# Will this change to a Trainium2 kernel pass its check?

The kernel runs 3 model parts in a row (loftr, wavlm, wan) on the 8 cores of one Trainium2 chip. It is written with Tile and Bass and kept as a source tree under src/, which a build step joins into one file. The check builds it, runs it in the instruction-level simulator with the race detector on, and compares the outputs with a reference. The source before the change passes.

## The change

~~~diff
--- a/src/common/exchange.py
+++ b/src/common/exchange.py
@@ -1,7 +1,7 @@
 ALL = [list(range(8))]
 GATHER, SCATTER, ROWS = "R p f -> S p R f", "R p S f -> S p R f", "R (S p) f -> S (R p) f"
-def _sends(tc, pairs, **how):
-    with tc.collective(replica_groups=ALL, shared_outs=[dst for dst, _ in pairs], sems=len(pairs)) as cc:
+def _sends(tc, pairs, stream=None, **how):
+    with tc.collective(replica_groups=ALL, shared_outs=[dst for dst, _ in pairs], sems=len(pairs), stream=stream) as cc:
         incs = [cc.remote_dma_broadcast_einops(dst, src, remote_sem=got, **how) for got, (dst, src) in zip(cc.sems, pairs)]
         for got, inc, (dst, _) in zip(cc.sems, incs, pairs):
             cc.wait_inc(got, inc, acquire=[dst])
@@ -13,5 +13,5 @@
     pool = tc.nc.gpsimd
     gate = pool.keepalive_nop([pool.lower_ap(after)])
     with tc.issue_after(gate.ins):
-        gather(tc, (dst, src), pattern=pattern)
+        _sends(tc, [(dst, src)], stream="quiet", repeat=pattern)
 
--- a/src/schedule.py
+++ b/src/schedule.py
@@ -30,77 +30,76 @@
     y0_all = nc.dram_tensor("y0_all", [8, 80, 768], BF16)
     y1_all = nc.dram_tensor("y1_all", [8, 64, 768], BF16)
     loftr.opening(h, s, k, l, ins)
-    with s.block(h, "stream_loftr"):
-        loftr_front.later_loads(s, l, ins, ("o", "mup"))
+    with s.block(h, "stream_loftr", small=s.late):
+        wan_loads.mem_rows(s, n, ins)
+        wan_loads.cross_columns(s, n, ins)
+        wan_loads.bias_rows(s.late, nc.sync, n, ins)
+        loftr_front.later_loads(s, l, ins, ("o",))
     wavlm.zeros(h, k, w)
     exchange.scatter(tc, (l["l_got"][:, :], l["l_send"][:, :]), pattern=exchange.ROWS)
     loftr.inside(h, k, l)
+    wan.mem_columns(h, k, n)
     with h.section("small_wavlm", [s.late]):
         wavlm_loads.small_loads(h, s.late, nc.scalar, k, w, ins)
     loftr.prefix(h, k, l)
     exchange.scatter(tc, (l["l_pab"][:, :], l["l_pre"][:, :]), pattern=exchange.ROWS)
+    wan.cross_project(h, k, n)
     with h.section("small_wan", [s.late]):
         wan_loads.vector_rows(h, s.late, nc.scalar, k["rows2"], ins)
     with s.block(h, "stream_wavlm", gate=l["l_pab"]):
-        loftr_front.later_loads(s, l, ins, ("mdown",))
+        loftr_front.later_loads(s, l, ins, ("mup", "mdown"))
         wavlm_loads.loads(s, w, ins)
         wan_loads.slot_columns(h, s, n, ins)
+    exchange.quiet_gather(
+        tc, n["n_kv2g"][:, :, :, :, :].rearrange("p t a r c -> p (t a) r c"), flat(n["n_kvs2"], "p t a c -> p (t a) c"),
+        "R p j c -> S p j R c", l["l_pab"][:, :])
     loftr.closing(h, k, l)
     wavlm.vector_table(h, k, w)
     wan.cond(h, k, n)
     wavlm.project(h, s, k, w, l["l_y"], l["l_y"][:, :, 0:NA])
     exchange.gather(tc, (flat(w["w_kg"]), flat3(w["w_ks"])), (w["w_vg"][:, :, :], w["w_vs"][:, :]))
     loftr.rows_out(h, k, l)
-    wan.keep_warm(h, k, 14)
+    wan.cross_keys(h, k, n)
+    wan.keep_warm(h, k, 8)
     wavlm.attention(h, s, k, w, l["l_y"], l["l_y"][:, :, 0:NA])
     with s.block(h, "stream_mod", gate=w["w_vg"], small=s.late):
-        wan_loads.mem_rows(s, n, ins)
-        wavlm_loads.ffn_loads(s, w, ins)
         wan_loads.mod_columns(s, n, ins, 0)
         wan_loads.mod_columns(s, n, ins, 1)
+        wavlm_loads.ffn_loads(s, w, ins)
         wan_loads.late_small(h, s.late, nc.sync, n, ins)
     exchange.gather(tc, *((flat(w[f"w_xg{c}"]), flat3(w[f"w_nb{c}"])) for c in range(2)))
-    wan.mem_columns(h, k, n)
     wan.modulation(h, k, n)
     exchange.gather(tc, (n["n_modg"][:, :].rearrange("p (r c) -> p r c", r=8), n["n_msend"][:, :]))
     exchange.quiet_gather(tc, y0_all[:, :, :], l["l_ynat"][:, :], "R p f -> S R p f", w["w_xg1"][:, :, :, :])
     with s.block(h, "stream_cross", gate=w["w_xg1"]):
-        wan_loads.cross_columns(s, n, ins)
-        wan_loads.square(s, n, ins, "cq", range(0, 1))
+        wan_loads.square(s, n, ins, "cq", range(0, 3))
     wavlm.feed_forward(h, k, w)
     exchange.scatter(tc, *((flat(w[f"w_parts{c}"]), flat(w[f"w_part{c}"])) for c in range(2)))
     wan.spread(h, k, n)
     wan.fold(h, n, range(0, 6))
-    wan.cross_project(h, k, n)
+    wan.keep_warm(h, k, 8)
     with s.block(h, "stream_o", gate=w["w_parts1"]):
-        wan_loads.square(s, n, ins, "cq", range(1, 3))
-        wan_loads.square(s, n, ins, "o", range(0, 1))
+        wan_loads.square(s, n, ins, "o", range(0, 3))
     wavlm.finish(h, k, w)
-    exchange.quiet_gather(
-        tc, n["n_kv2g"][:, :, :, :, :].rearrange("p t a r c -> p (t a) r c"), flat(n["n_kvs2"], "p t a c -> p (t a) c"),
-        "R p j c -> S p j R c", w["w_parts1"][:, :, :, :])
     wan.input_norm(h, k, n, w)
     exchange.gather(tc, (flat(n["n_ng"]), flat3(n["n_wn"])))
     wan.rope_tables(h, k, n)
     with s.block(h, "stream_cq", gate=n["n_ng"]):
         wan_loads.square(s, n, ins, "cq", range(3, 4))
-        wan_loads.square(s, n, ins, "o", range(1, 3))
+        wan_loads.square(s, n, ins, "o", range(3, 4))
+        wan_loads.square(s, n, ins, "co", range(0, 1))
     wan.keep_warm(h, k, 8)
     wan.queries_keys(h, k, n)
     exchange.gather(tc, (n["n_sg"][:, :], n["n_srow"][:, :]), pattern="R p f -> S (R p) f")
     wan.values_rope(h, k, n)
     wan.keep_warm(h, k, 6, bank=5)
     with s.block(h, "stream_co", gate=n["n_sg"]):
-        wan_loads.square(s, n, ins, "o", range(3, 4))
-        wan_loads.square(s, n, ins, "co", range(0, 2))
+        wan_loads.square(s, n, ins, "co", range(1, 4))
     wan.self_attention(h, k, n)
     exchange.scatter(tc, (flat(n["n_recv"]), flat(n["n_send"])))
-    wan.cross_keys(h, k, n)
-    wan.keep_warm(h, k, 8)
+    wan.keep_warm(h, k, 10)
     wan.zeros(h, n)
     wavlm.rows_out(h, k, w)
-    with s.block(h, "stream_last", gate=n["n_recv"]):
-        wan_loads.square(s, n, ins, "co", range(2, 4))
     wan.token_stages(h, k, n, w)
     with s.block(h, "stream_ffn"):
         wan_loads.feed_forward(s, n, ins)
--- a/src/wan/loads.py
+++ b/src/wan/loads.py
@@ -42,15 +42,17 @@
 def feed_forward(s, t, ins):
     s.load(t["n_wup"][:, :, :], weight_view(ins["wan_w_up"]), t["n_wup"])
     s.load(t["n_wdown"][:, :, :], ins["wan_w_down"].rearrange("(k p) n -> p k n", p=112), t["n_wdown"])
+def bias_rows(lane, engine, t, ins):
+    for i, name in enumerate(("b_ck", "b_cv")):
+        lane.up(engine.dma_start(out=t["n_bckv"][0:1, i * 192 : i * 192 + 192], in_=ins["wan_" + name].unsqueeze(0)), 16)
+    lane.holds(t["n_bckv"])
 def late_small(h, lane, engine, t, ins):
     for i, name in enumerate(("b_o", "b_cq", "b_co", "b_down")):
         lane.up(engine.dma_start(out=t["n_bias"][:, i, :], in_=ins["wan_" + name].rearrange("(n p) -> n p", p=128)), 16)
-    for i, name in enumerate(("b_ck", "b_cv")):
-        lane.up(engine.dma_start(out=t["n_bckv"][0:1, i * 192 : i * 192 + 192], in_=ins["wan_" + name].unsqueeze(0)), 16)
     half = h.me(engine) % 2
     for i, name in enumerate(("cos", "sin")):
         src = ins["wan_" + name].rearrange("(a p) d -> p a d", p=128)
         lane.up(engine.dma_start(out=t["n_csn"][:, i * 6 : i * 6 + 4, :], in_=src), 16)
         lane.up(engine.dma_start(out=t["n_csn"][:, i * 6 + 4 : i * 6 + 6, :], in_=src[:, bass.ds(half * 2, 2), :]), 16)
-    lane.holds(t["n_bias"], t["n_bckv"], t["n_csn"])
+    lane.holds(t["n_bias"], t["n_csn"])
 
--- a/src/wan/plan.py
+++ b/src/wan/plan.py
@@ -9,16 +9,16 @@
     *((f"n_hg{c}", [128, 8, 3, 64], BF16, "W1", 36864 + 3072 * c) for c in range(4)),
     *((f"n_part{c}", [128, 8, 3, 64], BF16, "W1", 49152 + 3072 * c) for c in range(4)),
     *((f"n_parts{c}", [128, 8, 3, 64], BF16, "W1", 61440 + 3072 * c) for c in range(4)),
-    ("n_raw", [128, 12, 3, 256], BF16, "WM", 0),
+    ("n_raw", [128, 12, 3, 256], BF16, "W1", 0),
     ("n_wckv", [128, 12, 384], BF16, "WM", 18432),
     ("n_wf", [128, 6, 6, 128], BF16, "WF", 0),
-    ("n_mem", [128, 2, 1536], BF16, "W1", 18432),
-    ("n_memT", [128, 12, 256], BF16, "W1", 24576),
-    ("n_junk", [128, 1536], BF16, "W2", 27648),
+    ("n_mem", [128, 2, 1536], BF16, "W2", 36864),
+    ("n_memT", [128, 12, 256], BF16, "W2", 27648),
+    ("n_junk", [128, 1536], BF16, "W1", 66048),
     ("n_junk32", [128, 2, 3, 128], F32, "W2", 30720),
-    ("n_kvs2", [128, 2, 2, 192], BF16, "AC", 23744),
-    ("n_kv2g", [128, 2, 2, 8, 192], BF16, "AC", 0),
-    ("n_k2T", [128, 12, 256], BF16, "AC", 12288),
+    ("n_kvs2", [128, 2, 2, 192], BF16, "AC", 31232),
+    ("n_kv2g", [128, 2, 2, 8, 192], BF16, "WM", 0),
+    ("n_k2T", [128, 12, 256], BF16, "WM", 12288),
     ("n_modg", [128, 72], F32, "CK", 15456),
     ("n_mods", [128, 72], F32, "CK", 15744),
     ("n_sc", [128, 12], BF16, "CK", 16032),
@@ -29,20 +29,20 @@
     ("n_gg", [128, 12], F32, "CK", 16224),
     ("n_r2", [128, 2], F32, "CK", 16288),
     ("n_bias", [12, 4, 128], BF16, "CK", 7264),
-    ("n_bckv", [1, 384], BF16, "CK", 8544),
+    ("n_bckv", [1, 384], BF16, "CK", 5152),
     ("n_wn", [128, 6, 64], BF16, "AC", 29888),
     ("n_ng", [128, 8, 6, 64], BF16, "W2", 18432),
     ("n_csn", [128, 12, 64], BF16, "W1", 64512),
     ("n_dup", [128, 12, 128], BF16, "W2", 24576),
     ("n_cs", [128, 2, 768], BF16, "WM", 24576),
-    ("n_kq", [128, 1792], BF16, "WM", 0),
-    ("n_rot", [128, 1792], BF16, "WM", 3584),
-    ("n_sqr", [128, 2, 512], BF16, "WM", 7168),
-    ("n_t1", [128, 2, 512], BF16, "WM", 9216),
+    ("n_kq", [128, 1792], BF16, "AC", 0),
+    ("n_rot", [128, 1792], BF16, "AC", 3584),
+    ("n_sqr", [128, 2, 512], BF16, "AC", 7168),
+    ("n_t1", [128, 2, 512], BF16, "AC", 9216),
     ("n_t2", [128, 2, 512], BF16, "AC", 33472),
-    ("n_rk", [128, 512], F32, "WM", 11264),
-    ("n_p", [128, 3, 512], BF16, "WM", 13312),
-    ("n_v", [128, 4, 256], BF16, "WM", 16384),
+    ("n_rk", [128, 512], F32, "AC", 11264),
+    ("n_p", [128, 3, 512], BF16, "AC", 13312),
+    ("n_v", [128, 4, 256], BF16, "AC", 16384),
     ("n_pT", [128, 4, 768], BF16, "WM", 18432),
     ("n_srow", [1, 1024], BF16, "AC", 25280),
     ("n_sg", [8, 1024], BF16, "AC", 31424),
@@ -56,18 +56,18 @@
     ("n_x2b", [128, 12, 64], BF16, "W2", 39936),
     ("n_x3", [128, 12, 64], F32, "W2", 41472),
     ("n_x3b", [128, 12, 64], BF16, "W2", 44544),
-    ("n_q2p", [128, 6, 4, 64], BF16, "WM", 0),
-    ("n_p2", [128, 6, 256], BF16, "WM", 3072),
-    ("n_pT2", [128, 12, 128], BF16, "WM", 6144),
-    ("n_cmix", [128, 12, 64], BF16, "WM", 9216),
-    ("n_c", [128, 12, 64], F32, "WM", 10752),
-    ("n_sq", [128, 12, 64], BF16, "WM", 13824),
-    ("n_n", [128, 12, 64], BF16, "WM", 15360),
-    *((f"n_h3{c}", [128, 3, 64], BF16, "WM", 16896 + 384 * c) for c in range(4)),
+    ("n_q2p", [128, 6, 4, 64], BF16, "AC", 0),
+    ("n_p2", [128, 6, 256], BF16, "AC", 3072),
+    ("n_pT2", [128, 12, 128], BF16, "AC", 6144),
+    ("n_cmix", [128, 12, 64], BF16, "AC", 9216),
+    ("n_c", [128, 12, 64], F32, "AC", 10752),
+    ("n_sq", [128, 12, 64], BF16, "AC", 13824),
+    ("n_n", [128, 12, 64], BF16, "AC", 15360),
+    *((f"n_h3{c}", [128, 3, 64], BF16, "AC", 16896 + 384 * c) for c in range(4)),
     ("n_rs", [128, 64], F32, "AC", 22528),
     ("n_hid", [112, 5, 512], BF16, "WM", 18432),
-    ("n_y", [128, 12, 64], BF16, "WM", 0),
-    ("n_ynat", [128, 768], BF16, "WM", 3072),
-    ("n_yall", [128, 8, 768], BF16, "AC", 0),
+    ("n_y", [128, 12, 64], BF16, "AC", 0),
+    ("n_ynat", [128, 768], BF16, "AC", 3072),
+    ("n_yall", [128, 8, 768], BF16, "WM", 0),
 ]
 
~~~

## Review

Nothing has been printed yet except the change itself, which moves tiles between the regions WM, AC, W1 and W2, moves n_kvs2 within AC and n_bckv within CK, and places the kv2 gather earlier. What does the present src/schedule.py hold, in order, up to line 80?

~~~text
$ cat -n src/schedule.py | sed -n '1,80p'
1	from src.common import consts, exchange
2	from src.common.arena import Arena, BF16
3	from src.common.lanes import Hands, Lane
4	from src.common.stream import Stream
5	from src.loftr import front as loftr_front
6	from src.loftr import layer as loftr
7	from src.loftr import plan as loftr_plan
8	from src.loftr.config import NA, NB
9	from src.wan import layer as wan
10	from src.wan import loads as wan_loads
11	from src.wan import plan as wan_plan
12	from src.wavlm import layer as wavlm
13	from src.wavlm import plan as wavlm_plan
14	from src.wavlm import qkv as wavlm_loads
15	def flat(t, pattern="p a b c -> p a (b c)"):
16	    return t[:, :, :, :].rearrange(pattern)
17	def flat3(t):
18	    return t[:, :, :].rearrange("p a b -> p (a b)")
19	def run(tc, ins, outs):
20	    nc = tc.nc
21	    arena = Arena(nc)
22	    h = Hands(tc)
23	    s = Stream(tc)
24	    s.small, s.rows, s.late, s.v = (Lane(tc, None, n) for n in ("small", "rows", "late", "v"))
25	    k = arena.plan(consts.ROWS)
26	    l, w, n = arena.plan(loftr_plan.ROWS), arena.plan(wavlm_plan.ROWS), arena.plan(wan_plan.ROWS)
27	    ins = {name: v[:] for name, v in ins.items()}
28	    ins["table"] = nc.inline_tensor(consts.table_data(), name="table_in")[:, :]
29	    ins["percore"] = nc.inline_tensor(consts.per_core_data().reshape(8 * 128, consts.PER_CORE), name="percore_in")[:, :]
30	    y0_all = nc.dram_tensor("y0_all", [8, 80, 768], BF16)
31	    y1_all = nc.dram_tensor("y1_all", [8, 64, 768], BF16)
32	    loftr.opening(h, s, k, l, ins)
33	    with s.block(h, "stream_loftr"):
34	        loftr_front.later_loads(s, l, ins, ("o", "mup"))
35	    wavlm.zeros(h, k, w)
36	    exchange.scatter(tc, (l["l_got"][:, :], l["l_send"][:, :]), pattern=exchange.ROWS)
37	    loftr.inside(h, k, l)
38	    with h.section("small_wavlm", [s.late]):
39	        wavlm_loads.small_loads(h, s.late, nc.scalar, k, w, ins)
40	    loftr.prefix(h, k, l)
41	    exchange.scatter(tc, (l["l_pab"][:, :], l["l_pre"][:, :]), pattern=exchange.ROWS)
42	    with h.section("small_wan", [s.late]):
43	        wan_loads.vector_rows(h, s.late, nc.scalar, k["rows2"], ins)
44	    with s.block(h, "stream_wavlm", gate=l["l_pab"]):
45	        loftr_front.later_loads(s, l, ins, ("mdown",))
46	        wavlm_loads.loads(s, w, ins)
47	        wan_loads.slot_columns(h, s, n, ins)
48	    loftr.closing(h, k, l)
49	    wavlm.vector_table(h, k, w)
50	    wan.cond(h, k, n)
51	    wavlm.project(h, s, k, w, l["l_y"], l["l_y"][:, :, 0:NA])
52	    exchange.gather(tc, (flat(w["w_kg"]), flat3(w["w_ks"])), (w["w_vg"][:, :, :], w["w_vs"][:, :]))
53	    loftr.rows_out(h, k, l)
54	    wan.keep_warm(h, k, 14)
55	    wavlm.attention(h, s, k, w, l["l_y"], l["l_y"][:, :, 0:NA])
56	    with s.block(h, "stream_mod", gate=w["w_vg"], small=s.late):
57	        wan_loads.mem_rows(s, n, ins)
58	        wavlm_loads.ffn_loads(s, w, ins)
59	        wan_loads.mod_columns(s, n, ins, 0)
60	        wan_loads.mod_columns(s, n, ins, 1)
61	        wan_loads.late_small(h, s.late, nc.sync, n, ins)
62	    exchange.gather(tc, *((flat(w[f"w_xg{c}"]), flat3(w[f"w_nb{c}"])) for c in range(2)))
63	    wan.mem_columns(h, k, n)
64	    wan.modulation(h, k, n)
65	    exchange.gather(tc, (n["n_modg"][:, :].rearrange("p (r c) -> p r c", r=8), n["n_msend"][:, :]))
66	    exchange.quiet_gather(tc, y0_all[:, :, :], l["l_ynat"][:, :], "R p f -> S R p f", w["w_xg1"][:, :, :, :])
67	    with s.block(h, "stream_cross", gate=w["w_xg1"]):
68	        wan_loads.cross_columns(s, n, ins)
69	        wan_loads.square(s, n, ins, "cq", range(0, 1))
70	    wavlm.feed_forward(h, k, w)
71	    exchange.scatter(tc, *((flat(w[f"w_parts{c}"]), flat(w[f"w_part{c}"])) for c in range(2)))
72	    wan.spread(h, k, n)
73	    wan.fold(h, n, range(0, 6))
74	    wan.cross_project(h, k, n)
75	    with s.block(h, "stream_o", gate=w["w_parts1"]):
76	        wan_loads.square(s, n, ins, "cq", range(1, 3))
77	        wan_loads.square(s, n, ins, "o", range(0, 1))
78	    wavlm.finish(h, k, w)
79	    exchange.quiet_gather(
80	        tc, n["n_kv2g"][:, :, :, :, :].rearrange("p t a r c -> p (t a) r c"), flat(n["n_kvs2"], "p t a c -> p (t a) c"),
~~~

The schedule up to line 80 is printed and the rest is not. Which tiles of src/loftr/plan.py lie in AC, WM, W1, W2 and CK, and at which offsets?

~~~text
$ cat -n src/loftr/plan.py | sed -n '1,37p'
1	from src.common.arena import BF16, F32
2	ROWS = [
3	    ("l_wk", [128, 6, 768], BF16, "W1", 0),
4	    ("l_wv", [128, 6, 768], BF16, "W1", 9216),
5	    ("l_wq", [128, 6, 768], BF16, "W1", 18432),
6	    ("l_wo", [128, 6, 768], BF16, "W1", 27648),
7	    ("l_wup", [128, 6, 1536], BF16, "W1", 36864),
8	    ("l_wdown", [128, 12, 768], BF16, "W1", 55296),
9	    ("l_bias", [12, 5, 128], BF16, "CK", 7264),
10	    ("l_bv", [1, 768], BF16, "CK", 8544),
11	    ("l_vrows", [128, 128], BF16, "CK", 10080),
12	    ("l_xrow", [80, 768], BF16, "AC", 1856),
13	    ("l_xT", [128, 6, 80], BF16, "AC", 3392),
14	    ("l_c", [128, 6, 80], F32, "AC", 4352),
15	    ("l_sq", [128, 6, 80], BF16, "AC", 6272),
16	    ("l_rs", [128, 80], F32, "AC", 7232),
17	    ("l_n", [128, 6, 80], BF16, "AC", 7552),
18	    ("l_h", [128, 6, 80], BF16, "AC", 8512),
19	    ("l_kT", [128, 6, 80], BF16, "AC", 9472),
20	    ("l_e1", [128, 480], F32, "AC", 10432),
21	    ("l_e2", [128, 480], F32, "AC", 12352),
22	    ("l_qbd", [128, 6, 2, 80], BF16, "AC", 14272),
23	    ("l_v1", [80, 12, 65], BF16, "AC", 16192),
24	    ("l_knat", [80, 768], BF16, "AC", 17760),
25	    ("l_send", [128, 780], BF16, "AC", 19296),
26	    ("l_got", [128, 780], BF16, "AC", 26496),
27	    ("l_pre", [128, 780], BF16, "AC", 28064),
28	    ("l_pab", [128, 780], BF16, "AC", 29632),
29	    ("l_sm", [80, 12, 80], BF16, "AC", 33344),
30	    ("l_x1", [128, 6, 80], F32, "AC", 36864),
31	    ("l_mix", [80, 768], BF16, "AC", 10432),
32	    ("l_mixT", [128, 6, 80], BF16, "AC", 12352),
33	    ("l_x1b", [128, 6, 80], BF16, "AC", 17760),
34	    ("l_hid", [128, 12, 80], BF16, "AC", 20864),
35	    ("l_y", [128, 6, 80], BF16, "AC", 22784),
36	    ("l_ynat", [80, 768], BF16, "AC", 23744),
37	]
~~~

The change moves n_raw, n_mem, n_memT, n_kvs2 and n_bckv in the wan plan. Which tiles of src/wavlm/plan.py lie in the same regions, and at which offsets?

~~~text
$ cat -n src/wavlm/plan.py | sed -n '1,38p'
1	from src.common.arena import BF16, F32
2	ROWS = [
3	    ("w_wk", [128, 6, 768], BF16, "W2", 0),
4	    ("w_wv", [128, 6, 768], BF16, "W2", 9216),
5	    ("w_wq", [128, 6, 768], BF16, "W2", 18432),
6	    ("w_wo", [128, 6, 768], BF16, "W2", 27648),
7	    ("w_wup", [128, 6, 384], BF16, "W2", 36864),
8	    ("w_wdown", [128, 3, 768], BF16, "W2", 41472),
9	    ("w_bias", [6, 5, 128], BF16, "CK", 10336),
10	    ("w_bv", [1, 768], BF16, "CK", 11616),
11	    ("w_mixT", [128, 6, 64], BF16, "CK", 13152),
12	    ("w_vs", [64, 768], BF16, "CK", 13920),
13	    ("w_pos", [128, 6, 256], BF16, "WF", 0),
14	    ("w_qbd", [128, 6, 2, 64], BF16, "WF", 3072),
15	    ("w_vn", [128, 2, 768], BF16, "WF", 4608),
16	    ("w_vg", [64, 8, 768], BF16, "AC", 0),
17	    ("w_kg", [128, 8, 6, 64], BF16, "AC", 12288),
18	    ("w_ks", [128, 6, 64], BF16, "AC", 18432),
19	    ("w_neg", [128, 6], F32, "AC", 19200),
20	    ("w_sum", [128, 6], F32, "AC", 19232),
21	    ("w_x1", [128, 6, 64], F32, "AC", 19456),
22	    ("w_x1b", [128, 6, 64], BF16, "AC", 20992),
23	    ("w_rs", [128, 64], F32, "AC", 21760),
24	    ("w_sq", [128, 6, 64], BF16, "AC", 22016),
25	    ("w_p", [128, 6, 256], BF16, "AC", 25280),
26	    ("w_pT", [128, 12, 128], BF16, "AC", 28352),
27	    ("w_c", [128, 6, 64], F32, "AC", 31424),
28	    ("w_n", [128, 6, 64], F32, "AC", 32960),
29	    *((f"w_nb{c}", [128, 3, 64], BF16, "AC", 34496 + 384 * c) for c in range(2)),
30	    ("w_hid", [128, 3, 512], BF16, "AC", 35264),
31	    *((f"w_xg{c}", [128, 8, 3, 64], BF16, "W2", 3072 * c) for c in range(2)),
32	    *((f"w_part{c}", [128, 8, 3, 64], BF16, "W2", 6144 + 3072 * c) for c in range(2)),
33	    *((f"w_parts{c}", [128, 8, 3, 64], BF16, "W2", 12288 + 3072 * c) for c in range(2)),
34	    ("w_x2", [128, 6, 64], F32, "AC", 25280),
35	    ("w_x2b", [128, 6, 64], BF16, "AC", 26816),
36	    ("w_y", [128, 6, 64], BF16, "AC", 27584),
37	    ("w_ynat", [64, 768], BF16, "AC", 28352),
38	]
~~~

The diff printed parts of the wan plan but not its whole. Which tiles does src/wan/plan.py hold beside the moved ones, and at which offsets?

~~~text
$ cat -n src/wan/plan.py | sed -n '1,72p'
1	from src.common.arena import BF16, F32
2	ROWS = [
3	    ("n_wmod", [128, 12, 1152], BF16, "W1", 36864),
4	    *((f"n_wo{q}", [128, 3, 1536], BF16, "W1", 9216 * q) for q in range(4)),
5	    *((f"n_wcq{q}", [128, 3, 1536], BF16, "W1", 36864 + 9216 * q) for q in range(4)),
6	    *((f"n_wco{q}", [128, 3, 1536], BF16, "W2", 9216 * q) for q in range(4)),
7	    ("n_wup", [128, 12, 560], BF16, "W1", 0),
8	    ("n_wdown", [112, 5, 1536], BF16, "W1", 13440),
9	    *((f"n_hg{c}", [128, 8, 3, 64], BF16, "W1", 36864 + 3072 * c) for c in range(4)),
10	    *((f"n_part{c}", [128, 8, 3, 64], BF16, "W1", 49152 + 3072 * c) for c in range(4)),
11	    *((f"n_parts{c}", [128, 8, 3, 64], BF16, "W1", 61440 + 3072 * c) for c in range(4)),
12	    ("n_raw", [128, 12, 3, 256], BF16, "WM", 0),
13	    ("n_wckv", [128, 12, 384], BF16, "WM", 18432),
14	    ("n_wf", [128, 6, 6, 128], BF16, "WF", 0),
15	    ("n_mem", [128, 2, 1536], BF16, "W1", 18432),
16	    ("n_memT", [128, 12, 256], BF16, "W1", 24576),
17	    ("n_junk", [128, 1536], BF16, "W2", 27648),
18	    ("n_junk32", [128, 2, 3, 128], F32, "W2", 30720),
19	    ("n_kvs2", [128, 2, 2, 192], BF16, "AC", 23744),
20	    ("n_kv2g", [128, 2, 2, 8, 192], BF16, "AC", 0),
21	    ("n_k2T", [128, 12, 256], BF16, "AC", 12288),
22	    ("n_modg", [128, 72], F32, "CK", 15456),
23	    ("n_mods", [128, 72], F32, "CK", 15744),
24	    ("n_sc", [128, 12], BF16, "CK", 16032),
25	    ("n_mod0", [128, 12], BF16, "CK", 16064),
26	    ("n_bslot", [128, 8], F32, "CK", 16096),
27	    ("n_btmp", [128, 6], F32, "CK", 16320),
28	    ("n_msend", [128, 9], F32, "CK", 16160),
29	    ("n_gg", [128, 12], F32, "CK", 16224),
30	    ("n_r2", [128, 2], F32, "CK", 16288),
31	    ("n_bias", [12, 4, 128], BF16, "CK", 7264),
32	    ("n_bckv", [1, 384], BF16, "CK", 8544),
33	    ("n_wn", [128, 6, 64], BF16, "AC", 29888),
34	    ("n_ng", [128, 8, 6, 64], BF16, "W2", 18432),
35	    ("n_csn", [128, 12, 64], BF16, "W1", 64512),
36	    ("n_dup", [128, 12, 128], BF16, "W2", 24576),
37	    ("n_cs", [128, 2, 768], BF16, "WM", 24576),
38	    ("n_kq", [128, 1792], BF16, "WM", 0),
39	    ("n_rot", [128, 1792], BF16, "WM", 3584),
40	    ("n_sqr", [128, 2, 512], BF16, "WM", 7168),
41	    ("n_t1", [128, 2, 512], BF16, "WM", 9216),
42	    ("n_t2", [128, 2, 512], BF16, "AC", 33472),
43	    ("n_rk", [128, 512], F32, "WM", 11264),
44	    ("n_p", [128, 3, 512], BF16, "WM", 13312),
45	    ("n_v", [128, 4, 256], BF16, "WM", 16384),
46	    ("n_pT", [128, 4, 768], BF16, "WM", 18432),
47	    ("n_srow", [1, 1024], BF16, "AC", 25280),
48	    ("n_sg", [8, 1024], BF16, "AC", 31424),
49	    ("n_neg", [128, 6], F32, "AC", 23296),
50	    ("n_tot", [128, 6], F32, "AC", 23328),
51	    ("n_rq", [128, 6], F32, "AC", 23360),
52	    ("n_send", [128, 8, 2, 64], BF16, "AC", 18432),
53	    ("n_recv", [128, 8, 2, 64], BF16, "AC", 20480),
54	    ("n_mixB", [128, 4, 64], BF16, "AC", 22784),
55	    ("n_x2", [128, 12, 64], F32, "W2", 36864),
56	    ("n_x2b", [128, 12, 64], BF16, "W2", 39936),
57	    ("n_x3", [128, 12, 64], F32, "W2", 41472),
58	    ("n_x3b", [128, 12, 64], BF16, "W2", 44544),
59	    ("n_q2p", [128, 6, 4, 64], BF16, "WM", 0),
60	    ("n_p2", [128, 6, 256], BF16, "WM", 3072),
61	    ("n_pT2", [128, 12, 128], BF16, "WM", 6144),
62	    ("n_cmix", [128, 12, 64], BF16, "WM", 9216),
63	    ("n_c", [128, 12, 64], F32, "WM", 10752),
64	    ("n_sq", [128, 12, 64], BF16, "WM", 13824),
65	    ("n_n", [128, 12, 64], BF16, "WM", 15360),
66	    *((f"n_h3{c}", [128, 3, 64], BF16, "WM", 16896 + 384 * c) for c in range(4)),
67	    ("n_rs", [128, 64], F32, "AC", 22528),
68	    ("n_hid", [112, 5, 512], BF16, "WM", 18432),
69	    ("n_y", [128, 12, 64], BF16, "WM", 0),
70	    ("n_ynat", [128, 768], BF16, "WM", 3072),
71	    ("n_yall", [128, 8, 768], BF16, "AC", 0),
72	]
~~~

Lines 79-80 put the old kv2 gather after wavlm.finish. Candidate hazards: shared bytes of n_raw, n_memT, n_junk, n_kvs2, n_bckv and the kv2g family; small lane counts; the early quiet gather. How is quiet_gather gated?

~~~text
$ cat -n src/common/exchange.py | sed -n '1,16p'
1	ALL = [list(range(8))]
2	GATHER, SCATTER, ROWS = "R p f -> S p R f", "R p S f -> S p R f", "R (S p) f -> S (R p) f"
3	def _sends(tc, pairs, **how):
4	    with tc.collective(replica_groups=ALL, shared_outs=[dst for dst, _ in pairs], sems=len(pairs)) as cc:
5	        incs = [cc.remote_dma_broadcast_einops(dst, src, remote_sem=got, **how) for got, (dst, src) in zip(cc.sems, pairs)]
6	        for got, inc, (dst, _) in zip(cc.sems, incs, pairs):
7	            cc.wait_inc(got, inc, acquire=[dst])
8	def gather(tc, *pairs, pattern=GATHER):
9	    _sends(tc, pairs, repeat=pattern)
10	def scatter(tc, *pairs, pattern=SCATTER):
11	    _sends(tc, pairs, rearrange=pattern)
12	def quiet_gather(tc, dst, src, pattern, after):
13	    pool = tc.nc.gpsimd
14	    gate = pool.keepalive_nop([pool.lower_ap(after)])
15	    with tc.issue_after(gate.ins):
16	        gather(tc, (dst, src), pattern=pattern)
~~~

n_bckv moves to CK 5152 and spans 768 bytes, so it ends at 5920. Which constants of src/common/consts.py lie in CK around 5152 to 5920?

~~~text
$ cat -n src/common/consts.py | sed -n '1,67p'
1	import numpy as np
2	from concourse import mybir
3	from src.common.arena import BF16, F32
4	ALU = mybir.AluOpType
5	TOKENS = 80
6	IDENT, FLIP, SWAP, EARLIER, EVERY, CAUSAL, TABLE = 0, 128, 256, 384, 512, 640, 720
7	HALF, PER_CORE = 0, 8
8	ROWS = [
9	    ("ident", [128, 128], BF16, "CK", 0),
10	    ("flip", [128, 128], BF16, "CK", 256),
11	    ("swap", [128, 128], BF16, "CK", 512),
12	    ("ones", [128, 128], BF16, "CK", 768),
13	    ("causal", [80, 80], BF16, "CK", 1024),
14	    ("pick80", [12, 12, 80], BF16, "CK", 1184),
15	    ("pick64", [12, 12, 64], BF16, "CK", 3104),
16	    ("earlier", [128, 128], BF16, "CK", 4640),
17	    ("every", [128, 128], BF16, "CK", 4896),
18	    ("percore", [128, PER_CORE], F32, "CK", 6688),
19	    ("cols", [128, 4], BF16, "CK", 16128),
20	    ("vecs", [128, 24], F32, "CK", 6752),
21	    ("vecs2", [128, 104], F32, "CK", 6848),
22	    ("rows2", [128, 128], BF16, "WF", 7680),
23	    ("eye", [128, 128], F32, "AC", 0),
24	    ("table", [128, TABLE - 128], F32, "AC", 20864),
25	]
26	def table_data():
27	    t = np.zeros((128, TABLE), np.float32)
28	    eye = np.eye(128, dtype=np.float32)
29	    t[:, IDENT : IDENT + 128] = eye
30	    half = np.fliplr(np.eye(64, dtype=np.float32))
31	    t[0:64, FLIP : FLIP + 64] = half
32	    t[64:128, FLIP + 64 : FLIP + 128] = half
33	    for i in range(64):
34	        t[2 * i + 1, SWAP + 2 * i] = -1.0
35	        t[2 * i, SWAP + 2 * i + 1] = 1.0
36	    same = np.tile(np.eye(16, dtype=np.float32), (8, 8))
37	    before = np.kron(np.triu(np.ones((8, 8), np.float32), 1), np.ones((16, 16), np.float32))
38	    t[:, EARLIER : EARLIER + 128] = same * before
39	    t[:, EVERY : EVERY + 128] = same
40	    for r in range(80):
41	        for c in range(80):
42	            t[r, CAUSAL + c] = float(r <= c and (c < 64 or r >= 64))
43	    return t
44	def per_core_data():
45	    t = np.zeros((8, 128, PER_CORE), np.float32)
46	    for core in range(8):
47	        t[core, :, HALF + core % 2] = 1.0
48	    return t
49	def first(h, k):
50	    h.nc.vector.tensor_copy(k["ident"][:, :], k["eye"][:, :])
51	    return h.dve.up(h.nc.vector.memset(k["ones"][:, :], 1.0))
52	def selectors(h, k):
53	    e, eye = h.nc.gpsimd, k["eye"]
54	    def pick(name, n):
55	        return h.pool.up(e.tensor_copy(k[name][:, :, :], eye[0:12, 0:12].unsqueeze(2).to_broadcast([12, 12, n])))
56	    first = pick("pick80", 80)
57	    pick("pick64", 64)
58	    return first
59	def rest(h, k):
60	    e, t = h.nc.gpsimd, k["table"]
61	    e.tensor_copy(k["causal"][:, :], t[0:80, CAUSAL - 128 : CAUSAL - 48])
62	    e.memset(k["cols"][:, 0:1], 1.0)
63	    e.memset(k["cols"][:, 1:2], 0.5)
64	    e.tensor_copy(k["cols"][:, 2:4], k["percore"][:, HALF : HALF + 2])
65	    for name, at in (("earlier", EARLIER), ("every", EVERY), ("flip", FLIP), ("swap", SWAP)):
66	        ins = e.tensor_copy(k[name][:, :], t[:, at - 128 : at])
67	    h.pool.up(ins)
~~~

src/loftr/plan.py places l_wk and l_wv at W1 0 to 18432, where n_raw now goes. When do src/loftr/layer.py stages read those weights and which tiles do their sections hold?

~~~text
$ cat -n src/loftr/layer.py | sed -n '1,67p'
1	from src.common import consts, vectors
2	from src.common.warm import warm
3	from src.common.lanes import GELU, LN_EXP
4	from src.loftr import attend, close, front
5	def _names(t, *names):
6	    return [t["l_" + n] for n in names]
7	def opening(h, s, k, t, ins):
8	    nc = h.nc
9	    with h.section("loftr_front", [*s.ring, s.small, s.rows]):
10	        nc.gpsimd.memset(t["l_qbd"][:, :, :, :], 0.0)
11	        zeroed = h.pool.up(nc.gpsimd.memset(t["l_v1"][:, :, :], 1.0))
12	        front.loads(h, s, k, t, ins)
13	        h.table(LN_EXP)
14	        h.dve.wait(*s.at["eye"])
15	        h.pe.wait(h.dve, consts.first(h, k))
16	        x = front.tokens_in(h, s, k, t)
17	        h.pool.wait(*s.at["eye"])
18	        picks = consts.selectors(h, k)
19	        for name in ("table", "percore"):
20	            h.pool.wait(*s.at[name])
21	        consts.rest(h, k)
22	        h.pe.wait(s.rows, s.rows.n)
23	        vectors.turn(h, k["vecs"], t["l_vrows"], 0, 12, k["ident"], h.bank[7])
24	        have = front.first_norm(h, k, t, x)
25	        h.pe.wait(h.pool, picks)
26	        h.act.wait(h.pool, zeroed)
27	        h.dve.wait(h.pool, zeroed)
28	        kT, v1 = front.keys_values(h, s, k, t, have)
29	        front.states(h, k, t, kT, v1)
30	        used = [*h.bank[0:6], h.bank[7]]
31	        h.pe.holds(*_names(t, "xrow", "kT", "knat", "v1", "h", "wk", "wv", "bias", "bv", "vrows"), *used)
32	        h.pe.holds(*(k[n] for n in ("ident", "ones", "pick80")))
33	        h.dve.holds(*_names(t, "xT", "c", "sq", "rs", "n", "h", "kT", "e1", "v1", "send"), *used)
34	        h.dve.holds(*(k[n] for n in ("ident", "ones", "vecs")))
35	        h.act.holds(*_names(t, "c", "sq", "e1", "v1", "knat", "send", "n", "h"), k["vecs"], *used)
36	        h.pool.holds(t["l_qbd"], *(k[n] for n in ("flip", "swap", "causal", "pick80", "pick64", "earlier", "every", "percore", "cols", "table", "eye")))
37	def inside(h, k, t):
38	    with h.section("loftr_inside"):
39	        attend.inside(h, k, t, front.queries(h, k, t))
40	        vectors.turn(h, k["vecs"], t["l_vrows"], 12, 24, k["ident"], h.bank[7])
41	        warm(h, k, h.bank[3], 4)
42	        h.pe.holds(*_names(t, "kT", "qbd", "vrows", "wq", "h", "bias"), k["ident"], k["pick80"], *h.bank[3:8])
43	        h.act.holds(t["l_e2"])
44	        h.dve.holds(*_names(t, "sm", "e2", "qbd"), k["causal"], k["vecs"], *h.bank[4:8])
45	def prefix(h, k, t):
46	    with h.section("loftr_prefix"):
47	        attend.before(h, k, t)
48	        warm(h, k, h.bank[7], 10)
49	        h.pe.holds(t["l_got"], k["earlier"], k["every"], k["ident"], *h.bank[0:2], h.bank[7])
50	        h.act.holds(t["l_pre"], h.bank[0])
51	        h.dve.holds(t["l_pre"], h.bank[1])
52	def closing(h, k, t):
53	    with h.section("loftr_close"):
54	        mixed = attend.mix(h, k, t)
55	        x1, x1b = close.project(h, k, t, mixed)
56	        have = close.second_norm(h, k, t, x1b)
57	        h.table(GELU)
58	        y = close.feed_forward(h, k, t, have)
59	        h.pe.holds(*_names(t, "sm", "v1", "qbd", "pab", "mix", "mixT", "x1b", "sq", "h", "hid", "wo", "wup", "wdown", "bias"), *h.bank)
60	        h.pe.holds(*(k[n] for n in ("ident", "ones", "pick80")))
61	        h.dve.holds(*_names(t, "rs", "mix", "x1", "xT", "c", "sq", "n", "h", "y"), k["vecs"], *h.bank)
62	        h.act.holds(*_names(t, "mixT", "x1", "x1b", "c", "sq", "hid", "n", "h"), k["vecs"], *h.bank)
63	def rows_out(h, k, t):
64	    with h.section("loftr_rows"):
65	        close.token_major(h, k, t)
66	        h.pe.holds(t["l_y"], k["ident"], h.bank[1])
67	        h.act.holds(t["l_ynat"], h.bank[1])
~~~

CK 5152 to 6688 is free by consts.py lines 17-18. The change passes stream="quiet" to tc.collective. Where in the Tile files is collective defined?

~~~text
$ grep -rnE 'def collective|def tile_critical|def issue_after|class .*[Cc]ollective|def wait_inc|def keepalive_nop|def remote_dma_broadcast_einops|SETS_IN_TURN' lib/concourse
(library or docs, not printed)
~~~

The library pages may state what a collective stream is and how collectives are ordered among themselves. Which pages describe tc.collective and shared_outs by name?

~~~text
$ grep -rnE 'shared_outs|tc\.collective|tile_critical|tc\.issue_after' docs
(library or docs, not printed)
~~~

The docs grep placed critical sections in 02-tile.md from line 118. How does a section with done handle its semaphores, and what do engines wait for on entry?

~~~text
$ cat -n docs/trainium-docs/programming-models/02-tile.md | sed -n '116,185p'
(library or docs, not printed)
~~~

The grep placed TileCollectiveContext at tile.py line 603. What does its description say on streams, shared outputs, and the order in which each core must issue the sends and waits?

~~~text
$ cat -n lib/concourse/tile.py | sed -n '603,682p'
(library or docs, not printed)
~~~

By tile.py lines 603-682, a collective in a different stream on the same groups uses barrier semaphores and a token of its own; its order against the others comes only from a ring slot or kept semaphore that both take, and from DMA queues in common. The plan moves tiles that later squares overwrite. Which stage bodies in src/wan still read n_raw and n_ng, and where do table switches stand?

~~~text
$ grep -rnE 'n_raw"|n_ng"|h\.table\(|s\.at\[|n_mixB"|n_recv"|n_n"|n_h3|n_ynat"|n_yall"|n_y"\]' src
src/wan/tokens.py:24:    recv = t["n_recv"]
src/wan/tokens.py:26:    mixB = dve.up(nc.vector.tensor_tensor(t["n_mixB"][:, :, :], pairs[:, :, 0, 1, :], pairs[:, :, 1, 1, :], ALU.add))
src/wan/tokens.py:29:        return t["n_mixB"][:, j, :] if i == 1 else recv[:, 2 * j + i // 2, 0, :]
src/wan/tokens.py:33:    pe.holds(*(t[f"n_wo{q}"] for q in range(4)), t["n_recv"], at=done[1])
src/wan/tokens.py:110:        out=t["n_n"][:, :, :], kt=KT, n=N, eps=EPS,
src/wan/tokens.py:113:        h, x=t["n_n"], out=None, gain=t["n_mods"][:, SCALE2 : SCALE2 + 12], bias=t["n_mods"][:, SHIFT2 : SHIFT2 + 12], kt=KT,
src/wan/tokens.py:114:        chunks=[t[f"n_h3{c}"] for c in range(4)])
src/wan/layer.py:11:        h.table(LN_EXP)
src/wan/layer.py:99:        h.table(GELU)
src/wan/close.py:19:        pe.wait(act, act.up(nc.scalar.copy(t["n_y"][:, 6 * b : 6 * b + 6, :], t["n_x2"][:, 6 * b : 6 * b + 6, :])))
src/wan/close.py:22:            ins = nc.tensor.transpose(out, t["n_y"][:, 6 * b + i, :], k["ident"][:, :])
src/wan/close.py:24:    act.up(nc.scalar.copy(t["n_ynat"][:, :], view))
src/wan/plan.py:12:    ("n_raw", [128, 12, 3, 256], BF16, "WM", 0),
src/wan/plan.py:34:    ("n_ng", [128, 8, 6, 64], BF16, "W2", 18432),
src/wan/plan.py:53:    ("n_recv", [128, 8, 2, 64], BF16, "AC", 20480),
src/wan/plan.py:54:    ("n_mixB", [128, 4, 64], BF16, "AC", 22784),
src/wan/plan.py:65:    ("n_n", [128, 12, 64], BF16, "WM", 15360),
src/wan/plan.py:66:    *((f"n_h3{c}", [128, 3, 64], BF16, "WM", 16896 + 384 * c) for c in range(4)),
src/wan/plan.py:70:    ("n_ynat", [128, 768], BF16, "WM", 3072),
src/wan/plan.py:71:    ("n_yall", [128, 8, 768], BF16, "AC", 0),
src/wan/mod.py:36:                bank[:, i : i + 1], lhsT=t["n_raw"][:, kk, i // 2, (i % 2) * 128 : (i % 2) * 128 + 128],
src/wan/mod.py:59:            low = t["n_raw"][:, 6 + kk, :, bass.ds(at[0], 128)]
src/wan/mod.py:60:            top = t["n_raw"][:, kk, :, bass.ds(at[1], 128)]
src/wan/loads.py:37:        s.load(t["n_raw"][:, :, i, :], weight_view(ins["wan_" + name])[:, :, bass.ds(first * 128, 256)], t["n_raw"])
src/wan/qkv.py:8:    ng, wf = t["n_ng"], t["n_wf"]
src/wan/qkv.py:60:                    out, lhsT=t["n_ng"][:, r, kk, :], rhs=t["n_wf"][:, kk, VA : VA + 2, :], start=kk == 0, stop=kk == 5,
src/wavlm/layer.py:29:        h.table(GELU)
src/wavlm/layer.py:39:        h.table(LN_EXP)
src/schedule.py:83:    exchange.gather(tc, (flat(n["n_ng"]), flat3(n["n_wn"])))
src/schedule.py:85:    with s.block(h, "stream_cq", gate=n["n_ng"]):
src/schedule.py:97:    exchange.scatter(tc, (flat(n["n_recv"]), flat(n["n_send"])))
src/schedule.py:102:    with s.block(h, "stream_last", gate=n["n_recv"]):
src/schedule.py:107:    exchange.gather(tc, *((flat(n[f"n_hg{c}"]), flat3(n[f"n_h3{c}"])) for c in range(4)))
src/schedule.py:117:    exchange.gather(tc, (n["n_yall"][:, :, :], n["n_ynat"][:, :]))
src/schedule.py:120:        (nc.sync, nc.scalar)[half].dma_start(out=dst, in_=n["n_yall"][half * 64 : half * 64 + 64, :, :])
src/loftr/layer.py:13:        h.table(LN_EXP)
src/loftr/layer.py:14:        h.dve.wait(*s.at["eye"])
src/loftr/layer.py:17:        h.pool.wait(*s.at["eye"])
src/loftr/layer.py:20:            h.pool.wait(*s.at[name])
src/loftr/layer.py:57:        h.table(GELU)
(44 lines in all)
~~~

The table grep placed switches at wan/layer.py 11, wavlm/layer.py 29 and 39, so LN_EXP is set before the new cross_keys place; mod.py 36, 59, 60 are the readers of n_raw in that list. The body of src/wan/selfatt.py, the wait_inc source and most of tokens.py stayed unread.

## Verdict

1. The change advances the cross K/V chain, moves tiles and puts quiet gathers on their own stream.
2. Content lifetimes are compared here. n_bckv takes CK 5152 to 5920, between every (ends 5152) and percore (6688). n_kvs2 takes AC 31232 to 32768, between l_pab (29632+1560=31192) and l_sm (33344). n_memT and n_mem in W2 are consumed before w_wo and w_wup load.
3. n_raw takes W1 0 to 18432, loaded after l_wk and l_wv were used; mod.py 36, 59 and 60 read it before stream_o writes n_wo0 and n_wo1.
4. n_kv2g and n_k2T fill WM 0 to 18432 until tokens; n_kq, n_p, n_v, n_q2p and n_h3 move to AC 0 to 18432, where w_vg and w_kg are finished. n_wco2 covers n_ng after values_rope (qkv.py 60).
5. Lane late: bias_rows adds two increments of 16, 32 in all, and then holds n_bckv; no hazard was found there.
6. The heaviest risk is the quiet stream. The gate of the kv2 gather reads l_pab, which does not depend on that gather. No cycle was found.
7. Open: selfatt.py, the wait_inc code and most of tokens.py were unread; likely harmless, because offsets within the moved family are kept.

Forecast: passes.

## The check

~~~text
tile_stack_loftr_wavlm_wan.py: 37 modules, 1868 lines
Relative error of output 0 in the simulator: 3.018e-03
Relative error of output 1 in the simulator: 8.437e-03
Relative error of output 2 in the simulator: 8.072e-03
1 passed
~~~

## What the pass rests on

The check passed, with relative errors of at most 8.437e-03. The verdict did not name n_junk; its placement is the buffer choice tested here. crosskv.py line 39 writes n_junk, and in the changed order that stage stands between the w_wo load and wavlm.attention. Does the old place at W2 27648 fail?

n_junk at W1 66048 keeps the scratch output of the Square in crosskv.py line 39 away from w_wo, which starts at W2 27648. In the changed schedule stream_wavlm loads w_wo, then cross_keys writes n_junk, then wavlm.attention holds w_wo on PE. With n_junk at W2 27648 its 3072 bytes per partition replace the first third of the 9216 bytes of w_wo. No second load of w_wo stands between that write and its reader, so the simulator should report a read of w_wo bytes last written through n_junk.

~~~diff
--- a/src/wan/plan.py
+++ b/src/wan/plan.py
@@ -14,7 +14,7 @@
     ("n_wf", [128, 6, 6, 128], BF16, "WF", 0),
     ("n_mem", [128, 2, 1536], BF16, "W2", 36864),
     ("n_memT", [128, 12, 256], BF16, "W2", 27648),
-    ("n_junk", [128, 1536], BF16, "W1", 66048),
+    ("n_junk", [128, 1536], BF16, "W2", 27648),
     ("n_junk32", [128, 2, 3, 128], F32, "W2", 30720),
     ("n_kvs2", [128, 2, 2, 192], BF16, "AC", 31232),
     ("n_kv2g", [128, 2, 2, 8, 192], BF16, "WM", 0),
~~~

Bad read: the build should succeed, and the simulator should stop at a PE matmul in wavlm.attention that reads w_wo, likely with a message that the bytes are potentially conflicting with n_junk.

~~~text
tile_stack_loftr_wavlm_wan.py: 37 modules, 1868 lines
E   concourse.bass_interp.WorkerFailure: Worker process crashed during simulation: 1 (exit code 1), 2 (exit code 1), 3 (exit code 1), 4 (exit code 1), 5 (exit code 1), 6 (exit code 1), 7 (exit code 1)
E   Worker 1 raised RuntimeError: Attempt to read data for sbuf tensor timed_kernel/w_wo_147 (id: 60) accessed memory that's potentially conflicting with
E     - timed_kernel/n_junk_215 (debug: Some(OpDebugInfo(OpDebugInfoData { op_name: None, tensorizer_id: None, filename: Some("tile_stack_loftr_wavlm_wan.py"), lineno: Some(25), bass_funcname: Some("common_arena__Arena.place"), kernel_name: Some("test_tile_stack_loftr_wavlm_wan:timed_kernel"), 
E    [len(self.mem_ids) = 185]
E   caused by RuntimeError: in instruction I-1340: OpDebugInfo(OpDebugInfoData { op_name: None, tensorizer_id: None, filename: Some("tile_stack_loftr_wavlm_wan.py"), lineno: Some(222), bass_funcname: Some("common_matmul__weight_cols"), kernel_name: Some("test_tile_stack_loftr_wavlm_wan:timed_kernel"), 
E   (The other workers' errors are in this exception's `raised`, and on stderr.)
1 failed
~~~

## Why

The verdict "passes" was right. In src/schedule.py the change moves wan.cross_keys ahead of wavlm.attention and behind stream_wavlm, which loads w_wo at W2 27648. The Square in src/wan/crosskv.py line 39 writes n_junk, which the changed src/wan/plan.py places at W1 66048, in another region than w_wo. With n_junk alone put back at W2 27648, the run failed: Worker 1 reported a read of w_wo potentially conflicting with n_junk, in weight_cols. That bears out this one placement; the runs do not isolate the quiet stream, the late lane or the other moved tiles. Here n_junk and w_wo shared bytes without failure while cross_keys came after wavlm.attention, as before the change; with cross_keys between the load of w_wo and its reader, separate bytes passed and shared bytes failed.

Read before the verdict: src/schedule.py:1-80, src/loftr/plan.py:1-37, src/wavlm/plan.py:1-38, src/wan/plan.py:1-72, src/common/exchange.py:1-16, src/common/consts.py:1-67, src/loftr/layer.py:1-67, docs/trainium-docs/programming-models/02-tile.md:116-185, lib/concourse/tile.py:603-682.
